# Will this change to a Trainium2 kernel pass its check?

The kernel runs 3 model parts in a row (loftr, citri, dsdec) on the 8 cores of one Trainium2 chip. It is written with Tile and Bass and kept as a source tree under src/, which a build step joins into one file. The check builds it, runs it in the instruction-level simulator with the race detector on, and compares the outputs with a reference. The source before the change passes.

## The change

~~~diff
--- a/src/citri/conv.py
+++ b/src/citri/conv.py
@@ -1,13 +1,7 @@
 from src.citri.config import CONV_N, FIRST, OWN_IN, OWN_OUT, TAPS
 from src.common.ops import OP, spread
 BANKS = (0, 1, 7)
-def diagonals(k, n, b):
-    k.nc.vector.wait_ge(k.act, n.act)
-    k.nc.vector.wait_ge(k.pool, 2)
-    for j in range(TAPS):
-        k.nc.vector.tensor_scalar(k.a.diag[:, b, j, :], k.a.ident[:], k.a.vc2[:, j * 8 + b:j * 8 + b + 1], None, OP.mult).then_inc(k.dve, 1)
-    return n._replace(dve=n.dve + TAPS)
-def diagonals_on_pool(k, n, blocks, act):
+def diagonals(k, n, blocks, act):
     k.nc.gpsimd.wait_ge(k.act, act)
     for b in blocks:
         taps = k.a.vc2[:, 0:88].rearrange("p (j b) -> p j b", b=8)[:, :, b]
@@ -16,17 +10,15 @@
     return n._replace(pool=n.pool + len(blocks))
 def edges(k, n):
     nc, a = k.nc, k.a
-    nc.gpsimd.wait_ge(k.act, n.act)
-    nc.gpsimd.wait_ge(k.dve, n.dve)
+    for engine, sem, first, m, e in ((nc.vector, k.dve, 128, 5, 2), (nc.gpsimd, k.pool, 122, 6, 3)):
+        engine.wait_ge(k.act, n.act)
+        engine.wait_ge(k.dve, n.dve)
+        engine.tensor_scalar(a.y0c[:, :, first:first + m], a.y0c[:, :, first:first + m], a.edge[:, e:e + 1], None, OP.mult).then_inc(sem, 1)
     at = 0
     for first, m in (*OWN_IN, (150, 32)):
         nc.gpsimd.tensor_copy(a.y0o[:, :, at:at + m], a.y0c[:, :, first:first + m]).then_inc(k.pool, 1)
         at += m
-    nc.vector.wait_ge(k.act, n.act)
-    nc.vector.wait_ge(k.dve, n.dve)
-    for first, m, e in ((128, 5, 2), (122, 6, 3)):
-        nc.vector.tensor_scalar(a.y0c[:, :, first:first + m], a.y0c[:, :, first:first + m], a.edge[:, e:e + 1], None, OP.mult).then_inc(k.dve, 1)
-    return n._replace(dve=n.dve + 2, pool=n.pool + 3)
+    return n._replace(dve=n.dve + 1, pool=n.pool + 4)
 def run(k, n):
     nc, a = k.nc, k.a
     for b in range(8):
--- a/src/citri/load.py
+++ b/src/citri/load.py
@@ -1,5 +1,5 @@
 from src.common import consts, stream
-WUP, WDOWN, WSQ, WEX = 6, (10, 11, 14, 15), 12, 13
+WUP, WDOWN, WSQ, WEX = 4, (8, 9, 12, 13), 10, 11
 PIECES = ((0, 6), (6, 8), (8, 12), (12, 16))
 def second(k, start, counts):
     a, ins = k.a, k.ins
@@ -13,7 +13,8 @@
     consts.rows(k.nc.gpsimd, k.small[2], k.a.vr2b, [k.ins["citri_" + v] for v in ("g_a0", "b_a0", "b_up0", "b_down0", "b_sq0", "b_ex0", "ls0")])
 def taps(k, n):
     k.nc.tensor.wait_ge(k.small[1], 16)
-    return consts.turn(k, n, k.a.vr2, 88, 6, k.a.vc2[:, 0:88])
+    k.nc.tensor.wait_ge(k.act, n.act)
+    return consts.turn(k, n, k.a.vr2, 88, 0, k.a.vc2[:, 0:88])
 def columns(k, n):
     k.nc.tensor.wait_ge(k.small[2], 112)
     n = consts.turn(k, n, k.a.vr2b, 57, 2, k.a.vc2[:, 88:145])
--- a/src/citri/norm.py
+++ b/src/citri/norm.py
@@ -1,6 +1,6 @@
 from src.citri import conv
 from src.citri.config import VEC
-from src.common import norms
+from src.common import consts, norms
 def run(k, n, pe):
     nc, a = k.nc, k.a
     for i, (engine, copy, sem) in enumerate(((nc.scalar, nc.scalar.copy, k.act), (nc.vector, nc.vector.tensor_copy, k.dve), (nc.scalar, nc.scalar.copy, k.act))):
@@ -8,13 +8,16 @@
         for src, b, c, m in conv.parts(a, i):
             copy(a.ub[:, b, c], src).then_inc(sem, 1)
     n = n._replace(act=n.act + 4, dve=n.dve + 2)
+    consts.warm(k, 2, 8)
     nc.tensor.wait_ge(k.act, n.act)
     nc.tensor.wait_ge(k.dve, n.dve)
     n = norms.mean(k, n, a.ones10[:], 2, 128, [a.ub[:, b, :] for b in range(8)], a.mu2[:])
+    consts.warm(k, 6, 24)
     spans = (slice(0, 3), slice(3, 6), slice(6, 8))
     n = norms.center(k, n, [(src, a.c2[:, b, c], a.mu2[:, c], m) for i in range(3) for src, b, c, m in conv.parts(a, i)],
                      [(a.c2[:, s, :], a.c2q[:, s, :], 2 * i + 2) for i, s in enumerate(spans)])
     n = norms.deviation(k, n, a.ones10[:], 3, 128, [(a.c2q[:, b, :], n.act - 2 + b // 3) for b in range(8)], a.eps[:, 1:2], a.rs3[:])
+    consts.warm(k, 6, 18)
     g, s = VEC["g_a"], VEC["b_a"]
     return norms.scale(k, n, a.c2, a.rs3[:], a.h3, ((0, 1, 2, 3), (4, 5, 6, 7)), a.vc2[:, g:g + 8], a.vc2[:, s:s + 8])
 
--- a/src/common/arena.py
+++ b/src/common/arena.py
@@ -12,8 +12,8 @@
     return out, base
 CONST = [
     ("ident", [128, 128], BF), ("ones5", [128, 128], BF), ("ones10", [128, 128], BF), ("ones11", [128, 128], BF),
-    ("onesrow", [1, 512], BF), ("edge", [128, 4], F32), ("eps", [128, 2], F32), ("brow", [1, 4, 512], BF),
-    ("vr1", [36, 128], BF), ("vc1", [128, 36], F32), ("vr2", [88, 128], BF), ("vr2b", [57, 128], BF), ("vc2", [128, 145], F32),
+    ("e0", [128, 182], BF), ("edge", [128, 4], F32), ("eps", [128, 2], F32), ("brow", [128, 4, 512], BF),
+    ("vr1", [8, 128], BF), ("vr1b", [20, 128], BF), ("vc1", [128, 28], F32), ("vr2", [88, 128], BF), ("vr2b", [57, 128], BF), ("vc2", [128, 145], F32),
     ("vr3", [32, 128], BF), ("vc3", [128, 32], F32), ("turn", [64, 64], BF), ("gc", [6, 512], BF), ("cs", [64, 2], F32), ("csb", [64, 2], BF),
 ]
 ACT1 = [
--- a/src/common/consts.py
+++ b/src/common/consts.py
@@ -4,16 +4,23 @@
 from src.loftr.config import ROWS
 def fixed(k, n):
     nc, a = k.nc, k.a
-    for t, v in ((a.ones5[:], 1 / 512), (a.onesrow[:], 1.0), (a.eps[:, 0:1], 1e-5), (a.eps[:, 1:2], 1e-6), (a.ones10[:], 1 / 1024), (a.ones11[:], 1 / 2048)):
+    for t, v in ((a.ones5[:], 1 / 512), (a.brow[:], 0.0), (a.e0[:], 0.0)):
+        nc.vector.memset(t, v).then_inc(k.dve, 1)
+    nc.vector.wait_ge(k.dve, n.dve + 3)
+    for t, v in ((a.e0[0:1, :], 1.0), (a.eps[:, 0:1], 1e-5), (a.eps[:, 1:2], 1e-6)):
         nc.vector.memset(t, v).then_inc(k.dve, 1)
     nc.gpsimd.memset(a.ident[:], 0.0).then_inc(k.pool, 1)
     nc.gpsimd.wait_ge(k.pool, n.pool + 1)
     nc.gpsimd.affine_select(out=a.ident[:], in_=a.ident[:], compare_op=OP.not_equal, fill=1.0, base=0, pattern=[[-1, 128]], channel_multiplier=1).then_inc(k.pool, 1)
     return n._replace(dve=n.dve + 6, pool=n.pool + 2)
-def warm(k, count):
+def means(k, n):
+    for t, v in ((k.a.ones10[:], 1 / 1024), (k.a.ones11[:], 1 / 2048)):
+        k.nc.vector.memset(t, v).then_inc(k.dve, 1)
+    return n._replace(dve=n.dve + 2)
+def warm(k, bank, count):
     for i in range(count):
-        k.nc.tensor.matmul(k.a.f32(3)[:, 0:128], k.a.ones5[:], k.a.ones5[:], start=True, stop=True)
-def edges(k, pid):
+        k.nc.tensor.matmul(k.a.f32(bank)[:, 0:128], k.a.ones5[:], k.a.ones5[:], start=True, stop=True)
+def edges(k, engine, pid):
     table = np.ones((8, 128, 4), np.float32)
     own = np.zeros(256, np.float32)
     for first, count, before, after in ROWS:
@@ -22,7 +29,7 @@
     table[0, :, 2] = 0
     table[7, :, 3] = 0
     masks = k.nc.inline_tensor(table, name="masks")
-    k.nc.scalar.dma_start(out=k.a.edge[:], in_=masks[bass.ds(pid, 1), :, :].rearrange("o p f -> (o p) f")).then_inc(k.small[4], 16)
+    engine.dma_start(out=k.a.edge[:], in_=masks[bass.ds(pid, 1), :, :].rearrange("o p f -> (o p) f")).then_inc(k.small[4], 16)
 def rows(engine, sem, tile, vectors):
     at = 0
     for v in vectors:
--- a/src/common/kernel.py
+++ b/src/common/kernel.py
@@ -9,7 +9,7 @@
         self.a = Arena(tc.nc)
         self.pe, self.act, self.dve, self.pool = (tc.alloc_semaphore(f"at_{n}") for n in Counts._fields)
         self.ring = [tc.alloc_semaphore(f"ring{i}") for i in range(RING)]
-        self.small = [tc.alloc_semaphore(f"small{i}") for i in range(8)]
+        self.small = [tc.alloc_semaphore(f"small{i}") for i in range(11)]
         self.fin = [tc.alloc_semaphore(f"fin{i}") for i in range(9)]
         self.mark = [tc.alloc_semaphore(f"mark{i}") for i in range(8)]
 def close(k, n, fin):
--- a/src/dsdec/load.py
+++ b/src/dsdec/load.py
@@ -1,6 +1,6 @@
 from src.common import consts
 from src.common.ops import OP
-WQ, WKV, WUK, LAT, ROT, WGATE, WUV, WO, WUP, WDOWN = 16, 17, 18, 19, 22, 23, 24, 28, 29, 30
+WQ, WKV, WUK, LAT, ROT, WGATE, WUV, WO, WUP, WDOWN = 14, 15, 16, 17, 20, 21, 22, 26, 27, 28
 def vectors(k):
     a, ins, pool = k.a, k.ins, k.nc.gpsimd
     consts.rows(pool, k.small[3], a.vr3, [ins["dsdec_g_a"], ins["dsdec_g_m"]])
--- a/src/loftr/kv.py
+++ b/src/loftr/kv.py
@@ -1,41 +1,36 @@
-from src.common import stream
 from src.common.ops import AF, OP
 from src.loftr.config import TILES
-from src.loftr.load import WK, WV
-def project(k, n):
+KEYS, VALUES = (2, 3), (6, 7)
+def project(k, n, t, h):
     nc, a = k.nc, k.a
-    nc.tensor.wait_ge(k.dve, 2)
-    for i, (w, load, row, bank) in enumerate(((a.wk, WK, 0, 2), (a.wv, WV, 1, 4))):
-        for t, (first, m) in enumerate(TILES):
-            out = a.f32(bank + t)[:m, :]
-            nc.tensor.matmul(out, a.onesrow[0:1, 0:m], a.brow[0:1, row, :], start=True, stop=False)
-            if i == t == 0:
-                nc.tensor.wait_ge(k.act, n.act)
-                nc.tensor.wait_ge(k.dve, n.dve)
-            if t == 0:
-                stream.wait(nc.tensor, k, load)
-            for b in range(4):
-                ins = nc.tensor.matmul(out, a.hT[:, b, first:first + m], w[:, b, :], start=False, stop=b == 3)
-            ins.then_inc(k.pe, 1)
-    return n._replace(pe=n.pe + 4)
-def activate(k, n):
+    first, m = TILES[t]
+    for i, (w, sem, bank) in enumerate(((a.wk, k.small[8], KEYS[t]), (a.wv, k.small[9], VALUES[t]))):
+        out = a.f32(bank)[:m, :]
+        nc.tensor.wait_ge(sem, 32)
+        nc.tensor.matmul(out, a.e0[:, 0:m], a.brow[:, i, :], start=True, stop=False)
+        for b in range(4):
+            if i == 0:
+                nc.tensor.wait_ge(*((k.act, h.act - (5, 1)[t] + b) if b < 2 else (k.dve, h.dve - (4, 1)[t] + b - 2)))
+            ins = nc.tensor.matmul(out, a.hT[:, b, first:first + m], w[:, b, :], start=False, stop=b == 3)
+        ins.then_inc(k.pe, 1)
+    return n._replace(pe=n.pe + 2)
+def activate(k, n, pe):
     nc, a = k.nc, k.a
     nc.vector.wait_ge(k.small[4], 16)
     nc.scalar.wait_ge(k.small[4], 16)
     for t, (first, m) in enumerate(TILES):
         nc.vector.tensor_copy(a.vv[:m, t, :, 64:65], a.edge[:m, t:t + 1].unsqueeze(1).broadcast_to([m, 4, 1])).then_inc(k.dve, 1)
     for t, (first, m) in enumerate(TILES):
-        nc.vector.wait_ge(k.pe, n.pe - 3 + t)
-        nc.vector.tensor_scalar(a.neg[:m, t, :], a.f32(2 + t)[:m, :], 0.0, None, OP.min).then_inc(k.dve, 1)
-    for t, (first, m) in enumerate(TILES):
-        p = a.f32(2 + t)[:m, :]
-        nc.scalar.wait_ge(k.dve, n.dve + 3 + t)
+        p = a.f32(KEYS[t])[:m, :]
+        nc.vector.wait_ge(k.pe, pe[t] - 1)
+        nc.vector.tensor_scalar(a.neg[:m, t, :], p, 0.0, None, OP.min).then_inc(k.dve, 1)
+        nc.scalar.wait_ge(k.dve, n.dve + 2 * t + 3)
         nc.scalar.activation(out=a.ek[:m, t, :], in_=a.neg[:m, t, :], func=AF.Exp).then_inc(k.act, 1)
         nc.vector.wait_ge(k.act, n.act + 3 * t + 1)
         nc.vector.scalar_tensor_tensor(a.kk[:m, t, :], p, 0.0, a.ek[:m, t, :], OP.max, OP.add).then_inc(k.dve, 1)
-        v = a.f32(4 + t)[:m, :].rearrange("p (g c) -> p g c", g=4)
+        v = a.f32(VALUES[t])[:m, :].rearrange("p (g c) -> p g c", g=4)
         mask = a.edge[:m, t:t + 1]
-        nc.scalar.wait_ge(k.pe, n.pe - 1 + t)
+        nc.scalar.wait_ge(k.pe, pe[t])
         nc.scalar.activation(out=a.vv[:m, t, :, 0:64], in_=v[:, :, 0:64], func=AF.Copy, scale=mask).then_inc(k.act, 1)
         nc.scalar.activation(out=a.vv[:m, t, :, 65:129], in_=v[:, :, 64:128], func=AF.Copy, scale=mask).then_inc(k.act, 1)
     return n._replace(act=n.act + 6, dve=n.dve + 6)
--- a/src/loftr/load.py
+++ b/src/loftr/load.py
@@ -1,29 +1,31 @@
 import concourse.bass as bass
 from src.common import consts, stream
-WK, WV, WQ, WO, WMUP, WMDOWN = range(6)
-def weights(k, names):
+WQ, WO, WMUP, WMDOWN = range(4)
+def weights(k, *names):
     tiles = dict(w_k=k.a.wk, w_v=k.a.wv, w_q=k.a.wq, w_o=k.a.wo, w_mup=k.a.wmup, w_mdown=k.a.wmdown)
     return [(tiles[name][:], k.ins["loftr_" + name].rearrange("(b p) c -> p b c", p=128), ()) for name in names]
 def start(k):
-    a, ins = k.a, k.ins
-    x, pid = ins["loftr_x"], k.nc.scalar.partition_id()
+    a, ins, sp, act = k.a, k.ins, k.nc.sync, k.nc.scalar
+    x, pid = ins["loftr_x"], sp.partition_id()
+    def bias(engine, sem, i, name):
+        engine.dma_start(out=a.brow[0:1, i, :], in_=ins["loftr_" + name].rearrange("(o c) -> o c", o=1)).then_inc(sem, 16)
     for at, tile, first, n in ((pid * 116 + 90, 0, 0, 128), ((pid * 12 + 91) % 96, 1, 0, 5), (pid * 12, 1, 5, 17), (pid * 32 + 1024, 1, 22, 32)):
-        k.nc.scalar.dma_start(out=a.x[first:first + n, tile, :], in_=x[bass.ds(at, n), :]).then_inc(k.small[5 + tile], 16)
-    consts.edges(k, pid)
-    sp, sem = k.nc.sync, k.small[0]
-    def bias(i, name):
-        sp.dma_start(out=a.brow[0:1, i, :], in_=ins["loftr_" + name].rearrange("(o c) -> o c", o=1)).then_inc(sem, 16)
-    stream.run(k, WK, weights(k, ["w_k"]))
-    consts.rows(sp, sem, a.vr1, [ins["loftr_g_a"], ins["loftr_b_a"]])
-    bias(0, "b_k")
-    bias(1, "b_v")
-    stream.run(k, WV, weights(k, ["w_v"]))
-    bias(2, "b_q")
-    consts.rows(sp, sem, a.vr1[8:], [ins["loftr_" + v] for v in ("g_m", "b_m", "b_mup", "b_mdown")])
-    bias(3, "b_o")
-    stream.run(k, WQ, weights(k, ["w_q", "w_o", "w_mup", "w_mdown"]))
+        sp.dma_start(out=a.x[first:first + n, tile, :], in_=x[bass.ds(at, n), :]).then_inc(k.small[5 + tile], 16)
+    consts.edges(k, sp, pid)
+    consts.rows(act, k.small[0], a.vr1, [ins["loftr_g_a"], ins["loftr_b_a"]])
+    act.wait_ge(k.dve, 2)
+    for i, (sem, w, b) in enumerate(((k.small[8], "w_k", "b_k"), (k.small[9], "w_v", "b_v"))):
+        ((out, src, _),) = weights(k, w)
+        act.dma_start(out=out, in_=src).then_inc(sem, 16)
+        bias(act, sem, i, b)
+    act.preload_act_table_set("natural_log_exp_and_others")
+    sp.wait_ge(k.dve, 2)
+    bias(sp, k.small[7], 2, "b_q")
+    bias(sp, k.small[7], 3, "b_o")
+    stream.run(k, WQ, weights(k, "w_q"))
+    consts.rows(sp, k.small[7], a.vr1b, [ins["loftr_" + v] for v in ("g_m", "b_m", "b_mup", "b_mdown")])
+    stream.run(k, WO, weights(k, "w_o", "w_mup", "w_mdown"))
 def columns(k, n):
-    k.nc.tensor.wait_ge(k.small[0], 160)
-    k.nc.tensor.wait_ge(k.pool, 2)
-    return consts.turn(k, n, k.a.vr1, 28, 7, k.a.vc1[:, 0:28])
+    k.nc.tensor.wait_ge(k.small[7], 96)
+    return consts.turn(k, n, k.a.vr1b, 20, 6, k.a.vc1[:, 8:28])
 
--- a/src/loftr/mlp.py
+++ b/src/loftr/mlp.py
@@ -1,4 +1,4 @@
-from src.common import norms, stream
+from src.common import consts, norms, stream
 from src.common.ops import AF, OP
 from src.loftr.config import NP, VEC
 from src.loftr.load import WMDOWN, WMUP
@@ -10,12 +10,15 @@
     nc.scalar.wait_ge(k.pe, n.pe)
     nc.scalar.copy(a.x1b[:, 2:4, :], half[1]).then_inc(k.act, 1)
     n = n._replace(act=n.act + 1, dve=n.dve + 1)
+    consts.warm(k, 1, 6)
     nc.tensor.wait_ge(k.act, n.act)
     nc.tensor.wait_ge(k.dve, n.dve)
     n = norms.mean(k, n, a.ones5[:], 7, NP, [a.x1b[:, b, :] for b in range(4)], a.mu1[:])
+    consts.warm(k, 1, 16)
     n = norms.center(k, n, [(half[h], a.c1[:, 2 * h:2 * h + 2, :], a.mu1[:], 2) for h in range(2)],
                      [(a.c1[:, 2 * h:2 * h + 2, :], a.c1q[:, 2 * h:2 * h + 2, :], h + 1) for h in range(2)])
     n = norms.deviation(k, n, a.ones5[:], 0, NP, [(a.c1q[:, b, :], n.act - 1 + b // 2) for b in range(4)], a.eps[:, 0:1], a.rs2[:])
+    consts.warm(k, 1, 16)
     return norms.scale(k, n, a.c1, a.rs2[:], a.h2, ((0, 1), (2, 3)), a.vc1[:, VEC["g_m"]:VEC["g_m"] + 4], a.vc1[:, VEC["b_m"]:VEC["b_m"] + 4])
 def up(k, n):
     nc, a = k.nc, k.a
@@ -35,6 +38,7 @@
 def down(k, n):
     nc, a = k.nc, k.a
     stream.wait(nc.tensor, k, WMDOWN)
+    nc.scalar.preload_act_table_set("natural_log_exp_and_others")
     for o in range(4):
         at = (o % 2) * NP
         out = a.f32(5 + o // 2)[:, at:at + NP]
--- a/src/loftr/norm.py
+++ b/src/loftr/norm.py
@@ -1,33 +1,51 @@
+from src.common import consts
 from src.common.ops import AF, OP
-from src.loftr.config import NP, TILES, VEC
+from src.loftr.config import TILES, VEC
 def run(k, n):
     nc, a = k.nc, k.a
-    for t, (first, m) in enumerate(TILES):
+    g, s = VEC["g_a"], VEC["b_a"]
+    def stats(t, m):
+        at = n.dve + 3 * t
         nc.vector.wait_ge(k.small[5 + t], (16, 48)[t])
         nc.vector.bn_stats(out=a.st1[:m, t, :], in_=a.x[:m, t, :]).then_inc(k.dve, 1)
-        nc.vector.wait_ge(k.dve, n.dve + 2 * t + 1)
+        nc.vector.wait_ge(k.dve, at + 1)
         nc.vector.bn_aggr(out=a.mv1[:m, t, :], in_=a.st1[:m, t, :]).then_inc(k.dve, 1)
-    for t, (first, m) in enumerate(TILES):
-        nc.scalar.wait_ge(k.dve, n.dve + 2 * t + 2)
+        nc.scalar.wait_ge(k.dve, at + 2)
         nc.scalar.activation(out=a.rs1[:m, t:t + 1], in_=a.mv1[:m, t, 1:2], func=AF.Ln, bias=a.eps[:m, 0:1]).then_inc(k.act, 1)
-        nc.scalar.wait_ge(k.act, n.act + 2 * t + 1)
+        nc.scalar.wait_ge(k.act, n.act + 5 * t + 1)
         nc.scalar.activation(out=a.rs1[:m, t:t + 1], in_=a.rs1[:m, t:t + 1], func=AF.Exp, scale=-0.5).then_inc(k.act, 1)
-        nc.vector.wait_ge(k.act, n.act + 2 * t + 2)
+    def rows(t, m):
+        nc.vector.wait_ge(k.act, n.act + 5 * t + 2)
         nc.vector.tensor_scalar(a.xh[:m, t, :], a.x[:m, t, :], a.mv1[:m, t, 0:1], a.rs1[:m, t:t + 1], OP.subtract, OP.mult).then_inc(k.dve, 1)
-        nc.tensor.wait_ge(k.dve, n.dve + 5 + t)
+        nc.tensor.wait_ge(k.dve, n.dve + 5 * t + 3)
         for b in range(4):
-            at = (b % 2) * NP + first
-            ins = nc.tensor.transpose(a.bf(b // 2)[:, at:at + m], a.xh[:m, t, b * 128:b * 128 + 128], a.ident[:m, :m])
+            ins = nc.tensor.transpose(a.bf(4 * t + b // 2)[:, b % 2 * 128:b % 2 * 128 + m], a.xh[:m, t, b * 128:b * 128 + 128], a.ident[:m, :m])
         ins.then_inc(k.pe, 1)
-    g, s = VEC["g_a"], VEC["b_a"]
+    def blocks(t, first, m, half):
+        for b in (2 * half, 2 * half + 1):
+            src = a.bf(4 * t + half)[:, b % 2 * 128:b % 2 * 128 + m]
+            out, gain, bias = a.hT[:, b, first:first + m], a.vc1[:, g + b:g + b + 1], a.vc1[:, s + b:s + b + 1]
+            if half == 0:
+                nc.scalar.activation(out=out, in_=src, func=AF.Identity, scale=gain, bias=bias).then_inc(k.act, 1)
+            else:
+                nc.vector.tensor_scalar(out, src, gain, bias, OP.mult, OP.add).then_inc(k.dve, 1)
+    (f0, m0), (f1, m1) = TILES
+    stats(0, m0)
+    nc.tensor.wait_ge(k.small[0], 32)
+    nc.tensor.wait_ge(k.pool, 2)
+    consts.turn(k, n, a.vr1, 8, 7, a.vc1[:, 0:8])
+    rows(0, m0)
     nc.scalar.wait_ge(k.pe, n.pe + 2)
+    nc.scalar.wait_ge(k.act, n.act + 3)
+    blocks(0, f0, m0, 0)
+    stats(1, m1)
     nc.vector.wait_ge(k.pe, n.pe + 2)
-    nc.vector.wait_ge(k.act, n.act)
-    for b in range(4):
-        src = a.bf(b // 2)[:, (b % 2) * NP:(b % 2) * NP + NP]
-        if b < 2:
-            nc.scalar.activation(out=a.hT[:, b, :], in_=src, func=AF.Identity, scale=a.vc1[:, g + b:g + b + 1], bias=a.vc1[:, s + b:s + b + 1]).then_inc(k.act, 1)
-        else:
-            nc.vector.tensor_scalar(a.hT[:, b, :], src, a.vc1[:, g + b:g + b + 1], a.vc1[:, s + b:s + b + 1], OP.mult, OP.add).then_inc(k.dve, 1)
-    return n._replace(pe=n.pe + 2, act=n.act + 6, dve=n.dve + 8)
+    nc.vector.wait_ge(k.act, n.act + 3)
+    blocks(0, f0, m0, 1)
+    rows(1, m1)
+    nc.scalar.wait_ge(k.pe, n.pe + 3)
+    blocks(1, f1, m1, 0)
+    nc.vector.wait_ge(k.pe, n.pe + 3)
+    blocks(1, f1, m1, 1)
+    return n._replace(pe=n.pe + 3, act=n.act + 9, dve=n.dve + 10)
 
--- a/src/loftr/oproj.py
+++ b/src/loftr/oproj.py
@@ -10,7 +10,7 @@
         c = slice(b * 128, b * 128 + 128)
         for t, (first, m) in enumerate(TILES):
             add(b, a.x[:m, t, c], a.ident[:m, :m], start=b % 2 == 0 and t == 0, cols=slice(first, first + m))
-        add(b, a.brow[0:1, 3, c], a.onesrow[0:1, 0:NP])
+        add(b, a.brow[:, 3, c], a.e0[:])
     stream.wait(nc.tensor, k, WO)
     for h in range(2):
         nc.tensor.wait_ge(k.dve, n.dve - 1 + h)
--- a/src/loftr/query.py
+++ b/src/loftr/query.py
@@ -5,22 +5,23 @@
 def project(k, n):
     nc, a = k.nc, k.a
     stream.wait(nc.tensor, k, WQ)
+    nc.tensor.wait_ge(k.small[7], 96)
     for h in range(2):
         for b in (2 * h, 2 * h + 1):
-            out = a.f32(6 + h)[:, (b % 2) * NP:(b % 2) * NP + NP]
-            nc.tensor.matmul(out, a.brow[0:1, 2, b * 128:b * 128 + 128], a.onesrow[0:1, 0:NP], start=True, stop=False)
+            out = a.f32(4 + h)[:, (b % 2) * NP:(b % 2) * NP + NP]
+            nc.tensor.matmul(out, a.brow[:, 2, b * 128:b * 128 + 128], a.e0[:], start=True, stop=False)
             for i in range(4):
                 ins = nc.tensor.matmul(out, a.wq[:, i, b * 128:b * 128 + 128], a.hT[:, i, :], start=False, stop=i == 3)
         ins.then_inc(k.pe, 1)
     for h in range(2):
         nc.vector.wait_ge(k.pe, n.pe + h + 1)
-        nc.vector.tensor_scalar(a.neg[:, h, 0:2 * NP], a.f32(6 + h)[:, 0:2 * NP], 0.0, None, OP.min).then_inc(k.dve, 1)
+        nc.vector.tensor_scalar(a.neg[:, h, 0:2 * NP], a.f32(4 + h)[:, 0:2 * NP], 0.0, None, OP.min).then_inc(k.dve, 1)
     for h in range(2):
         ek = a.ek[:, h, 0:2 * NP]
         nc.scalar.wait_ge(k.dve, n.dve + h + 1)
         nc.scalar.activation(out=ek, in_=a.neg[:, h, 0:2 * NP], func=AF.Exp).then_inc(k.act, 1)
         nc.vector.wait_ge(k.act, n.act + h + 1)
-        nc.vector.scalar_tensor_tensor(a.qT[:, 2 * h:2 * h + 2, :].rearrange("p b c -> p (b c)"), a.f32(6 + h)[:, 0:2 * NP], 0.0, ek, OP.max, OP.add).then_inc(k.dve, 1)
+        nc.vector.scalar_tensor_tensor(a.qT[:, 2 * h:2 * h + 2, :].rearrange("p b c -> p (b c)"), a.f32(4 + h)[:, 0:2 * NP], 0.0, ek, OP.max, OP.add).then_inc(k.dve, 1)
     return n._replace(pe=n.pe + 2, act=n.act + 2, dve=n.dve + 4)
 def mix(k, n):
     nc, a = k.nc, k.a
--- a/src/schedule.py
+++ b/src/schedule.py
@@ -15,36 +15,34 @@
     done |= {(k.mark[m], value): k.a.pick(name, "") for m, value, name in ready}
     return k.tc.tile_critical(name=f"section{i}", done=done)
 def first(k):
-    with section(k, 0, "01234567", "ident ones5 ones10 ones11 onesrow eps edge x vr1 brow vc1 xh st1 mv1 rs1 hT neg ek kk vv qT sn sd wk wv wq wo wmup wmdown "
+    with section(k, 0, "01234567", "ident ones5 ones10 ones11 e0 eps edge x vr1 vr1b brow vc1 xh st1 mv1 rs1 hT neg ek kk vv qT sn sd wk wv wq wo wmup wmdown "
                  "vr2 vr2b vc2 gl diag vr3 gc csb", (0, 4, "ssend")):
         load.start(k)
-        k.nc.scalar.preload_act_table_set("natural_log_exp_and_others")
         n = consts.fixed(k, START)
         k.nc.tensor.wait_ge(k.dve, 1)
-        consts.warm(k, 36)
+        consts.warm(k, 3, 60)
         load2.vectors(k)
         load3.vectors(k)
-        n = load.columns(k, n)
+        n = h = norm.run(k, n)
+        n = t0 = kv.project(k, n, 0, h)
         n = taps = load2.taps(k, n)
-        n = norm.run(k, n)
-        n = kv.project(k, n)
-        n = conv.diagonals(k, n, 1)
-        n = kv.activate(k, n)
+        n = t1 = kv.project(k, n, 1, h)
+        n = kv.activate(k, n, (t0.pe, t1.pe))
         n = kv.state(k, n, k.mark[0])
         n = query.project(k, n)
         n = load2.columns(k, n)
-        n = conv.diagonals(k, n, 2)
+        n = load.columns(k, n)
+        n = consts.means(k, n)
         n = state.blank(k, n)
-        n = conv.diagonals_on_pool(k, n, (0,), taps.act)
-        k.nc.tensor.wait_ge(k.dve, n.dve - 11)
-        consts.warm(k, 24)
+        n = conv.diagonals(k, n, (0, 1), taps.act)
+        consts.warm(k, 3, 24)
         close(k, n, k.fin[0])
     return n
 def second(k, n):
-    with section(k, 1, "01234567", "ident onesrow eps edge sall sn sd qT neg mixT x brow wo x1b mu1 c1 c1q rs2 h2 vc1 vc2 diag wmup hid1 wmdown wup wdown wsq wex y0c y0o ones5 "
+    with section(k, 1, "01234567", "ident e0 ones5 eps edge sall sn sd qT neg mixT x brow wo x1b mu1 c1 c1q rs2 h2 vc1 vc2 diag wmup hid1 wmdown wup wdown wsq wex y0c y0o "
                  "vr3 vc3 csb cs turn"):
         n = load3.columns(k, n)
-        n = conv.diagonals_on_pool(k, n, (3, 4, 5, 6), 0)
+        n = conv.diagonals(k, n, range(2, 8), 0)
         n = t = state.total(k, n)
         n = query.mix(k, n)
         q = n
@@ -52,14 +50,13 @@
         n = mlp.norm(k, n)
         n = u = mlp.up(k, n)
         n = load3.turn(k, n)
-        n = conv.diagonals(k, n, 7)
         n = mlp.down(k, n)
         stream.run(k, load2.WUP, load2.second(k, t.pe, (q.pe, o.pe, u.pe, n.pe)))
         n = conv.edges(k, n)
         close(k, n, k.fin[1])
     return n
 def third(k, n):
-    with section(k, 2, "01234567", "ident eps diag y0c y0o y0r ub mu2 ones10 c2 c2q rs3 h3 vc2 wup hid2 wdown yT ysum ysb wsq wq3 wkv wuk wukT lat latT qs qpad",
+    with section(k, 2, "01234567", "ident eps diag y0c y0o y0r ub mu2 ones10 c2 c2q rs3 h3 vc2 wup hid2 wdown yT ysum ysb wsq wq3 wkv wuk wukT lat latT qs qpad ones5",
                  (1, 3, "e2s")):
         n = c = conv.run(k, n)
         n = t = out.turn(k, n)
~~~

## Review

The diff renumbers the stream pieces, moves conv.diagonals to Pool, adds warm matmuls into banks 1, 2, 3 and 6, and reorders the first section. From the src/schedule.py hunk: which sections hold which tiles and banks, what do the done markers name, and what follows the third section's start?

~~~text
$ cat -n src/schedule.py | sed -n '1,80p'
1	from src.citri import conv, ffn, gate
2	from src.citri import load as load2
3	from src.citri import norm as norm2
4	from src.citri import out as out2
5	from src.common import consts, exchange, softmax, stream
6	from src.common.kernel import CLOSERS, START, close
7	from src.dsdec import attend, cache, final, latent
8	from src.dsdec import ffn as ffn3
9	from src.dsdec import load as load3
10	from src.dsdec import query as query3
11	from src.dsdec.config import SCALE
12	from src.loftr import kv, load, mlp, norm, oproj, out, query, state
13	def section(k, i, banks, names, *ready):
14	    done = {(k.fin[i], CLOSERS): k.a.pick(names, banks)}
15	    done |= {(k.mark[m], value): k.a.pick(name, "") for m, value, name in ready}
16	    return k.tc.tile_critical(name=f"section{i}", done=done)
17	def first(k):
18	    with section(k, 0, "01234567", "ident ones5 ones10 ones11 onesrow eps edge x vr1 brow vc1 xh st1 mv1 rs1 hT neg ek kk vv qT sn sd wk wv wq wo wmup wmdown "
19	                 "vr2 vr2b vc2 gl diag vr3 gc csb", (0, 4, "ssend")):
20	        load.start(k)
21	        k.nc.scalar.preload_act_table_set("natural_log_exp_and_others")
22	        n = consts.fixed(k, START)
23	        k.nc.tensor.wait_ge(k.dve, 1)
24	        consts.warm(k, 36)
25	        load2.vectors(k)
26	        load3.vectors(k)
27	        n = load.columns(k, n)
28	        n = taps = load2.taps(k, n)
29	        n = norm.run(k, n)
30	        n = kv.project(k, n)
31	        n = conv.diagonals(k, n, 1)
32	        n = kv.activate(k, n)
33	        n = kv.state(k, n, k.mark[0])
34	        n = query.project(k, n)
35	        n = load2.columns(k, n)
36	        n = conv.diagonals(k, n, 2)
37	        n = state.blank(k, n)
38	        n = conv.diagonals_on_pool(k, n, (0,), taps.act)
39	        k.nc.tensor.wait_ge(k.dve, n.dve - 11)
40	        consts.warm(k, 24)
41	        close(k, n, k.fin[0])
42	    return n
43	def second(k, n):
44	    with section(k, 1, "01234567", "ident onesrow eps edge sall sn sd qT neg mixT x brow wo x1b mu1 c1 c1q rs2 h2 vc1 vc2 diag wmup hid1 wmdown wup wdown wsq wex y0c y0o ones5 "
45	                 "vr3 vc3 csb cs turn"):
46	        n = load3.columns(k, n)
47	        n = conv.diagonals_on_pool(k, n, (3, 4, 5, 6), 0)
48	        n = t = state.total(k, n)
49	        n = query.mix(k, n)
50	        q = n
51	        n = o = oproj.run(k, n)
52	        n = mlp.norm(k, n)
53	        n = u = mlp.up(k, n)
54	        n = load3.turn(k, n)
55	        n = conv.diagonals(k, n, 7)
56	        n = mlp.down(k, n)
57	        stream.run(k, load2.WUP, load2.second(k, t.pe, (q.pe, o.pe, u.pe, n.pe)))
58	        n = conv.edges(k, n)
59	        close(k, n, k.fin[1])
60	    return n
61	def third(k, n):
62	    with section(k, 2, "01234567", "ident eps diag y0c y0o y0r ub mu2 ones10 c2 c2q rs3 h3 vc2 wup hid2 wdown yT ysum ysb wsq wq3 wkv wuk wukT lat latT qs qpad",
63	                 (1, 3, "e2s")):
64	        n = c = conv.run(k, n)
65	        n = t = out.turn(k, n)
66	        n = norm2.run(k, n, c.pe)
67	        n = load3.blank(k, n)
68	        n = ffn.up(k, n)
69	        stream.run(k, load3.WQ, load3.early(k))
70	        n = out.copy(k, n, t.pe)
71	        n = ffn.down(k, n)
72	        n = gate.squeeze(k, n, k.mark[1])
73	        n = cache.keys(k, n)
74	        n = cache.latents(k, n, 0, ((3, 5, 7), (4, 6, 1)), ((k.act, n.act), (k.dve, n.dve)))
75	        close(k, n, k.fin[2])
76	    return n
77	def fourth(k, n):
78	    with section(k, 3, "01234567", "ident eps e2r sq sqb vc2 gl wex x3f x3 yT y0o y1T y1r x3q xg vc3 r3 r3c ones10 wq3 wkv qn qr turn wukT lat rot latT rotT wgate wupg",
79	                 (2, 1, "kvs"), (3, 2, "qs")):
80	        n = e = gate.excite(k, n)
~~~

The lines showed sections 0 to 3, each with its tile list and banks, and marks 1 to 3 named in third and fourth; what follows line 80 was not shown. From the same file: which later sections use the tiles and piece numbers that the diff renumbers in src/dsdec/load.py?

~~~text
$ cat -n src/schedule.py | sed -n '80,135p'
80	        n = e = gate.excite(k, n)
81	        n = gate.forward(k, n)
82	        n = query3.norm(k, n)
83	        n = load3.pads(k, n)
84	        stream.run(k, load3.LAT + 2, load3.fourth(k, (k.pe, e.pe)))
85	        n = q = query3.project(k, n, k.mark[2])
86	        n = query3.absorb(k, n, k.mark[3])
87	        n = o = out2.own(k, n)
88	        n = cache.latents(k, n, 3, ((2, 3, 4), (5, 6, 0)), ((k.act, q.act), (k.dve, q.dve), (k.mark[2], 1), (k.mark[3], 2)))
89	        n = cache.rotary(k, n, (7, 3, 5))
90	        n = out2.turn(k, n, o.dve)
91	        close(k, n, k.fin[3])
92	    return n
93	def fifth(k, n):
94	    with section(k, 4, "01234567", "ident eps qall qpad kvall latn lsq gc krt turn latT rotT lat0 P smx PT lat ctxT wuv wo3 wupg fall", (4, 1, "mixs")) as here:
95	        n = final.blank(k, n)
96	        n = p = attend.pack(k, n)
97	        stream.run(k, load3.WUV, load3.fifth(k, (k.dve, p.dve)))
98	        k.nc.tensor.wait_ge(k.act, p.act)
99	        k.nc.tensor.wait_ge(k.dve, p.dve)
100	        n = latent.run(k, n, k.small[7])
101	        at = []
102	        for t in range(2):
103	            for s in (1, 0):
104	                if t == 0 and s == 0:
105	                    k.nc.tensor.wait_ge(k.dve, n.dve)
106	                n = attend.scores(k, n, t, s)
107	            at.append((n.pe, n.pe - 1))
108	        shifted = []
109	        for t in range(2):
110	            n = softmax.shift(k, n, attend.spans(k, t), k.a.smx[:, t, :], SCALE, at[t])
111	            shifted.append(n.dve)
112	        for t in range(2):
113	            n = w = attend.weights(k, n, t, shifted[t])
114	            n = d = softmax.divide(k, n, k.a.P[:, t, :], k.a.smx[:, t, :], w.act)
115	            n = attend.turn(k, n, t, d.dve)
116	        n = attend.context(k, n, k.small[7])
117	        n = attend.mix(k, n, k.mark[4])
118	        close(k, n, k.fin[4])
119	    return n, here
120	def run(k):
121	    n = first(k)
122	    state.gather(k)
123	    n = second(k, n)
124	    n = third(k, n)
125	    gate.gather(k)
126	    y0 = out.send(k)
127	    n = fourth(k, n)
128	    query3.scatter(k)
129	    y1 = out2.send(k)
130	    n, here = fifth(k, n)
131	    exchange.store(k, y0, k.outs[0], here)
132	    ffn3.gather_mix(k)
133	    with section(k, 5, "4", "wo3 mixall wdown3", (5, 1, "os")) as here:
134	        n = ffn3.oproj(k, n, k.mark[5])
135	        stream.run(k, load3.WDOWN, load3.down(k, (k.pe, n.pe)))
~~~

Lines 100 and 116 pass k.small[7] to latent.run and attend.context, while the diff now makes SP raise k.small[7] by 96 for the biases and vr1b. Across the whole of src/, which lines use k.small, and do the small[7] wait values in section 4 allow for that 96?

~~~text
$ grep -rnE 'small|def (run|context)\(k, n.*(sem|ready|load|lat)|wait_ge\((sem|own|ready|lat\w*), |then_inc\((sem|own|ready|lat\w*), ' src
src/citri/norm.py:9:            copy(a.ub[:, b, c], src).then_inc(sem, 1)
src/citri/load.py:12:    consts.rows(k.nc.gpsimd, k.small[1], k.a.vr2, [k.ins["citri_taps0"]])
src/citri/load.py:13:    consts.rows(k.nc.gpsimd, k.small[2], k.a.vr2b, [k.ins["citri_" + v] for v in ("g_a0", "b_a0", "b_up0", "b_down0", "b_sq0", "b_ex0", "ls0")])
src/citri/load.py:15:    k.nc.tensor.wait_ge(k.small[1], 16)
src/citri/load.py:18:    k.nc.tensor.wait_ge(k.small[2], 112)
src/schedule.py:100:        n = latent.run(k, n, k.small[7])
src/schedule.py:116:        n = attend.context(k, n, k.small[7])
src/common/stream.py:8:            sp.wait_ge(sem, value)
src/common/consts.py:25:    k.nc.scalar.dma_start(out=k.a.edge[:], in_=masks[bass.ds(pid, 1), :, :].rearrange("o p f -> (o p) f")).then_inc(k.small[4], 16)
src/common/consts.py:30:        engine.dma_start(out=tile[at:at + flat.shape[0], :], in_=flat).then_inc(sem, 16)
src/common/kernel.py:12:        self.small = [tc.alloc_semaphore(f"small{i}") for i in range(8)]
src/common/kernel.py:18:        engine.wait_ge(sem, count)
src/loftr/norm.py:6:        nc.vector.wait_ge(k.small[5 + t], (16, 48)[t])
src/loftr/kv.py:23:    nc.vector.wait_ge(k.small[4], 16)
src/loftr/kv.py:24:    nc.scalar.wait_ge(k.small[4], 16)
src/loftr/load.py:11:        k.nc.scalar.dma_start(out=a.x[first:first + n, tile, :], in_=x[bass.ds(at, n), :]).then_inc(k.small[5 + tile], 16)
src/loftr/load.py:13:    sp, sem = k.nc.sync, k.small[0]
src/loftr/load.py:15:        sp.dma_start(out=a.brow[0:1, i, :], in_=ins["loftr_" + name].rearrange("(o c) -> o c", o=1)).then_inc(sem, 16)
src/loftr/load.py:26:    k.nc.tensor.wait_ge(k.small[0], 160)
src/dsdec/final.py:22:        copy(a.y2r[:, h * 1024:h * 1024 + 1024], a.bf(h)[0:48, :]).then_inc(sem, 1)
src/dsdec/cache.py:16:        nc.tensor.wait_ge(sem, value)
src/dsdec/cache.py:32:                copy(a.latT[:, b, 2 * h:2 * h + 2, at:at + 256], src[:, :, s * 256:s * 256 + 256]).then_inc(sem, 1)
src/dsdec/attend.py:8:        copy(k.a.qpad[:].rearrange("p c b (r h) -> p h c b r", h=2)[:, h, :, :, 0:8], src).then_inc(sem, 1)
src/dsdec/attend.py:33:    copy(a.PT[:, t, 0:4, :].rearrange("p j c -> p (j c)"), bank[:, 0:384]).then_inc(sem, 1)
src/dsdec/attend.py:34:    copy(a.PT[0:1, t, 4, :], bank[0:1, 384:480]).then_inc(sem, 1)
src/dsdec/attend.py:52:        copy(a.ctxT[:, 2 * h:2 * h + 2, :].rearrange("p c n -> p (c n)"), a.f32(h)[:, 0:192]).then_inc(sem, 1)
src/dsdec/load.py:6:    consts.rows(pool, k.small[3], a.vr3, [ins["dsdec_g_a"], ins["dsdec_g_m"]])
src/dsdec/load.py:7:    pool.dma_start(out=a.gc[:], in_=ins["dsdec_g_c"].rearrange("(o c) -> o c", o=1).broadcast_to([6, 512])).then_inc(k.small[3], 16)
src/dsdec/load.py:10:            pool.dma_start(out=a.csb[32 * h:32 * h + 32, i:i + 1], in_=ins[name].rearrange("o c -> c o")).then_inc(k.small[3], 16)
src/dsdec/load.py:12:    k.nc.tensor.wait_ge(k.small[3], 112)
src/dsdec/load.py:20:    nc.vector.wait_ge(k.small[3], 112)
~~~

The complete list of k.small lines puts k.small[7] on schedule.py 100 and 116 before the change; the functions taking it were not matched. From line 100: what does latent.run do with that semaphore argument, which engine raises it, which waits, to what value, and for which data?

~~~text
$ cat -n src/dsdec/latent.py | sed -n '1,50p'
1	from src.common.ops import AF, OP
2	from src.dsdec.config import NEW
3	def run(k, n, sent):
4	    nc, a = k.nc, k.a
5	    kv = a.kvall[:].rearrange("b r c -> b (r c)")
6	    nc.scalar.activation(out=a.latn[:, 0:512], in_=kv[:, 0:512], func=AF.Square, accum_out=a.lsq[:, 0:1]).then_inc(k.act, 1)
7	    nc.scalar.wait_ge(k.act, n.act + 1)
8	    nc.scalar.activation(out=a.lsq[:, 1:2], in_=a.lsq[:, 0:1], func=AF.Ln, scale=1 / 512, bias=a.eps[0:6, 1:2]).then_inc(k.act, 1)
9	    nc.scalar.wait_ge(k.act, n.act + 2)
10	    nc.scalar.activation(out=a.lsq[:, 2:3], in_=a.lsq[:, 1:2], func=AF.Exp, scale=-0.5).then_inc(k.act, 1)
11	    nc.vector.wait_ge(k.act, n.act + 3)
12	    nc.vector.scalar_tensor_tensor(a.latn[:, 0:512], kv[:, 0:512], a.lsq[:, 2:3], a.gc[:], OP.mult, OP.mult).then_inc(k.dve, 1)
13	    nc.scalar.wait_ge(k.dve, n.dve + 1)
14	    nc.scalar.dma_start(out=a.lat0[:], in_=a.latn[:, 0:512]).then_inc(sent, 16)
15	    nc.tensor.transpose(a.bf(0)[0:64, 24:30], kv[:, 512:576], a.ident[0:6, 0:6])
16	    nc.tensor.wait_ge(k.dve, n.dve + 1)
17	    for c in range(4):
18	        ins = nc.tensor.transpose(a.bf(0)[:, c * 6:c * 6 + 6], a.latn[:, c * 128:c * 128 + 128], a.ident[0:6, 0:6])
19	    ins.then_inc(k.pe, 1)
20	    nc.vector.wait_ge(k.pe, n.pe + 1)
21	    nc.vector.tensor_copy(a.krt[:], a.bf(0)[0:64, 24:30]).then_inc(k.dve, 1)
22	    nc.tensor.wait_ge(k.dve, n.dve + 2)
23	    nc.tensor.matmul(a.f32(1)[0:64, 0:6], a.turn[:], a.krt[:], start=True, stop=True).then_inc(k.pe, 1)
24	    nc.vector.tensor_copy(a.latT[:, :, :, NEW], a.bf(0)[:, 0:24].rearrange("p (c b) -> p b c", c=4)).then_inc(k.dve, 1)
25	    nc.vector.wait_ge(k.pe, n.pe + 2)
26	    nc.vector.tensor_copy(a.rotT[:, :, NEW], a.f32(1)[0:64, 0:6]).then_inc(k.dve, 1)
27	    return n._replace(pe=n.pe + 2, act=n.act + 3, dve=n.dve + 4)
~~~

The grep matched attend.py lines 8, 33, 34 and 52 but no line in it that waits on k.small[7] by its argument name. From schedule.py line 116: what does attend.context wait for on that semaphore, to what value, and which data does the wait guard?

~~~text
$ cat -n src/dsdec/attend.py | sed -n '1,60p'
1	from src.common import softmax, stream
2	from src.dsdec.config import NEW, PAST, SCALE, SPANS
3	from src.dsdec.load import WUV
4	BANKS = ((4, 5), (6, 7))
5	def pack(k, n):
6	    for h, (copy, sem) in enumerate(((k.nc.vector.tensor_copy, k.dve), (k.nc.scalar.copy, k.act))):
7	        src = k.a.qall[:].rearrange("p r (c h) b -> p h c b r", h=2)[:, h]
8	        copy(k.a.qpad[:].rearrange("p c b (r h) -> p h c b r", h=2)[:, h, :, :, 0:8], src).then_inc(sem, 1)
9	    return n._replace(act=n.act + 1, dve=n.dve + 1)
10	def spans(k, t):
11	    return [k.a.f32(BANKS[t][s])[0:96, 0:m] for s, (at, m) in enumerate(SPANS)]
12	def scores(k, n, t, s):
13	    nc, a = k.nc, k.a
14	    at, m = SPANS[s]
15	    for c in range(5):
16	        for i in range(3):
17	            b, p = 3 * t + i, 128 if c < 4 else 64
18	            keys = a.latT[:, b, c, at:at + m] if c < 4 else a.rotT[:, b, at:at + m]
19	            ins = nc.tensor.matmul(a.f32(BANKS[t][s])[32 * i:32 * i + 32, 0:m], a.qpad[0:p, c, b, :], keys, start=c == 0, stop=c == 4)
20	    ins.then_inc(k.pe, 1)
21	    return n._replace(pe=n.pe + 1)
22	def weights(k, n, t, dve):
23	    return softmax.powers(k, n, spans(k, t), [k.a.P[:, t, at:at + m] for at, m in SPANS], k.a.smx[:, t, :], SCALE, dve)
24	def turn(k, n, t, dve):
25	    nc, a = k.nc, k.a
26	    bank = a.bf(2 + t)
27	    nc.tensor.wait_ge(k.dve, dve)
28	    for j, at in enumerate(PAST):
29	        nc.tensor.transpose(bank[:, j * 96:j * 96 + 96], a.P[:, t, at:at + 128], a.ident[0:96, 0:96])
30	    nc.tensor.transpose(bank[0:1, 384:480], a.P[:, t, NEW:NEW + 1], a.ident[0:96, 0:96]).then_inc(k.pe, 1)
31	    engine, copy, sem = ((nc.vector, nc.vector.tensor_copy, k.dve), (nc.scalar, nc.scalar.copy, k.act))[t]
32	    engine.wait_ge(k.pe, n.pe + 1)
33	    copy(a.PT[:, t, 0:4, :].rearrange("p j c -> p (j c)"), bank[:, 0:384]).then_inc(sem, 1)
34	    copy(a.PT[0:1, t, 4, :], bank[0:1, 384:480]).then_inc(sem, 1)
35	    return n._replace(pe=n.pe + 1, **({"act": n.act + 2} if t else {"dve": n.dve + 2}))
36	def context(k, n, new):
37	    nc, a = k.nc, k.a
38	    nc.tensor.wait_ge(new, 16)
39	    for t in range(2):
40	        nc.tensor.wait_ge(k.act if t else k.dve, n.act if t else n.dve)
41	        for c in range(4):
42	            for i in range(3):
43	                b, col = 3 * t + i, slice(32 * i, 32 * i + 16)
44	                out = a.f32(c // 2)[:, (c % 2) * 96 + b * 16:(c % 2) * 96 + b * 16 + 16]
45	                for j in range(4):
46	                    nc.tensor.matmul(out, a.lat[:, b, j, c * 128:c * 128 + 128], a.PT[:, t, j, col], start=j == 0, stop=False)
47	                ins = nc.tensor.matmul(out, a.lat0[0:1, b, c * 128:c * 128 + 128], a.PT[0:1, t, 4, col], start=False, stop=True)
48	            if t and c % 2:
49	                ins.then_inc(k.pe, 1)
50	    for h, (engine, copy, sem) in enumerate(((nc.scalar, nc.scalar.copy, k.act), (nc.vector, nc.vector.tensor_copy, k.dve))):
51	        engine.wait_ge(k.pe, n.pe + h + 1)
52	        copy(a.ctxT[:, 2 * h:2 * h + 2, :].rearrange("p c n -> p (c n)"), a.f32(h)[:, 0:192]).then_inc(sem, 1)
53	    return n._replace(pe=n.pe + 2, act=n.act + 1, dve=n.dve + 1)
54	def mix(k, n, mark):
55	    nc, a = k.nc, k.a
56	    for b in range(4):
57	        stream.wait(nc.tensor, k, WUV + b)
58	    nc.tensor.wait_ge(k.act, n.act)
59	    nc.tensor.wait_ge(k.dve, n.dve)
60	    for h in range(16):
~~~

Context waits for 16 on small[7], latent line 14 raises it after lat0's store, and the diff gives small[7] 96 earlier, so line 38 can pass before lat0 is written; line 47 reads lat0. Which files of the library state how the detector classifies a wait and unordered accesses?

~~~text
$ grep -rnE '[Ss]emaphore.?[Rr]ace|[Dd]ata.?[Rr]ace|SemRace|race.detect|RaceDetect' lib/concourse
(library or docs, not printed)
~~~

The results pointed to lib/concourse/race_detector.pyi, where line 42 declares a class SemaphoreRace derived from RaceCondition. From that file, starting at the module head: what makes the detector raise each of the two, and does a wait at 16 on a count already at 96 count as a semaphore race?

~~~text
$ cat -n lib/concourse/race_detector.pyi | sed -n '1,80p'
(library or docs, not printed)
~~~

That file declares SemaphoreRace and PsumBankConflict as kinds of RaceCondition; its lines 41 to 49 give no rule for the first, so the question stays open. From the class name: which pages in docs/ say when a semaphore race is raised rather than a memory race?

~~~text
$ grep -rnE 'SemaphoreRace|[Ss]emaphore race|semaphore.*(race|unordered|not ordered)|same semaphore|several (engines|queues).*semaphore|increments? .*(ambiguous|order)' docs
(library or docs, not printed)
~~~

The docs lines that were found did not state the detector's rule. The mismatched wait on small[7] is open as a data race on lat0 or a semaphore race. From the SemaphoreRace class in race_detector.pyi: where does the library name it or describe the updates that may satisfy a wait?

~~~text
$ grep -rnE 'SemaphoreRace|semaphore races?\b|satisf[a-z]+ (the|a|this) wait|wait (can|could|may) be (met|satisfied)|(concurrent|unordered|racing) (semaphore|increment|update)' lib/concourse
(library or docs, not printed)
~~~

The lines found by that grep give no rule for the semaphore race, so the class of that wait stays open. The other hazards: the warm banks 1, 2, 3 and 6 (3 was warm's bank before the change too) over live PSUM, and lat0's guards. From the lat0 name and the warm hunks: which lines of src/ touch lat0, or take PSUM banks 1, 2, 3 or 6 directly?

~~~text
$ grep -rnE 'lat0|(f32|bf)\((1|2|3|6|[a-z0-9 ]+[+] [a-z].*)\)|BANKS? =|sem_clear|\.clear\(|(turn|mean|deviation)\(k, n, a?[^)]*, [0-9], ' src
src/citri/norm.py:13:    n = norms.mean(k, n, a.ones10[:], 2, 128, [a.ub[:, b, :] for b in range(8)], a.mu2[:])
src/citri/norm.py:17:    n = norms.deviation(k, n, a.ones10[:], 3, 128, [(a.c2q[:, b, :], n.act - 2 + b // 3) for b in range(8)], a.eps[:, 1:2], a.rs3[:])
src/citri/gate.py:31:        ins = nc.tensor.matmul(a.f32(1)[:, o:o + 1], a.wex[:, o * 128:o * 128 + 128], a.sqb[:], start=True, stop=True)
src/citri/gate.py:34:    nc.vector.tensor_tensor(a.gl[:, 1, :], a.f32(1)[:, 0:8], a.vc2[:, VEC["b_ex"]:VEC["b_ex"] + 8], OP.add).then_inc(k.dve, 1)
src/citri/conv.py:3:BANKS = (0, 1, 7)
src/citri/ffn.py:25:        out = a.f32(4 + o % 4)[:, 0:128]
src/citri/load.py:16:    return consts.turn(k, n, k.a.vr2, 88, 6, k.a.vc2[:, 0:88])
src/citri/load.py:19:    n = consts.turn(k, n, k.a.vr2b, 57, 2, k.a.vc2[:, 88:145])
src/citri/out.py:12:        ins = nc.tensor.transpose(a.bf(1)[:, b * 128:b * 128 + 128], a.y1T[:, b, :], a.ident[:])
src/citri/out.py:15:    nc.scalar.copy(a.y1r[:], a.bf(1)).then_inc(k.act, 1)
src/schedule.py:94:    with section(k, 4, "01234567", "ident eps qall qpad kvall latn lsq gc krt turn latT rotT lat0 P smx PT lat ctxT wuv wo3 wupg fall", (4, 1, "mixs")) as here:
src/common/arena.py:3:BANKS = 8
src/common/arena.py:36:    ("kvs", [48, 72], BF), ("kvall", [6, 8, 72], BF), ("latn", [6, 576], BF), ("lsq", [6, 4], F32), ("lat0", [1, 6, 512], BF), ("krt", [64, 6], BF),
src/common/consts.py:15:        k.nc.tensor.matmul(k.a.f32(3)[:, 0:128], k.a.ones5[:], k.a.ones5[:], start=True, stop=True)
src/loftr/query.py:10:            out = a.f32(6 + h)[:, (b % 2) * NP:(b % 2) * NP + NP]
src/loftr/query.py:17:        nc.vector.tensor_scalar(a.neg[:, h, 0:2 * NP], a.f32(6 + h)[:, 0:2 * NP], 0.0, None, OP.min).then_inc(k.dve, 1)
src/loftr/query.py:23:        nc.vector.scalar_tensor_tensor(a.qT[:, 2 * h:2 * h + 2, :].rearrange("p b c -> p (b c)"), a.f32(6 + h)[:, 0:2 * NP], 0.0, ek, OP.max, OP.add).then_inc(k.dve, 1)
src/loftr/query.py:33:                ins = nc.tensor.matmul(a.f32(bank + h)[:, (g % 2) * NP:(g % 2) * NP + NP], w[:, g, :], a.qT[:, g, :], start=True, stop=True)
src/loftr/query.py:37:        nc.scalar.activation(out=den, in_=a.f32(3 + h)[:, 0:2 * NP], func=AF.Ln, bias=a.eps[:, 1:2]).then_inc(k.act, 1)
src/loftr/query.py:42:        nc.vector.tensor_tensor(a.mixT[:, 2 * h:2 * h + 2, :].rearrange("p b c -> p (b c)"), a.f32(1 + h)[:, 0:2 * NP], den, OP.mult).then_inc(k.dve, 1)
src/loftr/kv.py:10:            out = a.f32(bank + t)[:m, :]
src/loftr/kv.py:29:        nc.vector.tensor_scalar(a.neg[:m, t, :], a.f32(2 + t)[:m, :], 0.0, None, OP.min).then_inc(k.dve, 1)
src/loftr/kv.py:31:        p = a.f32(2 + t)[:m, :]
src/loftr/kv.py:36:        v = a.f32(4 + t)[:m, :].rearrange("p (g c) -> p g c", g=4)
src/loftr/mlp.py:7:    half = [a.f32(5 + h)[:, 0:2 * NP].rearrange("p (b c) -> p b c", b=2) for h in range(2)]
src/loftr/mlp.py:15:    n = norms.mean(k, n, a.ones5[:], 7, NP, [a.x1b[:, b, :] for b in range(4)], a.mu1[:])
src/loftr/mlp.py:18:    n = norms.deviation(k, n, a.ones5[:], 0, NP, [(a.c1q[:, b, :], n.act - 1 + b // 2) for b in range(4)], a.eps[:, 0:1], a.rs2[:])
src/loftr/mlp.py:24:        out = a.f32(1 + o % 4)[:, 0:NP]
src/loftr/mlp.py:40:        out = a.f32(5 + o // 2)[:, at:at + NP]
src/loftr/mlp.py:50:        src = a.f32(5 + o // 2)[:, (o % 2) * NP:(o % 2) * NP + NP]
src/loftr/load.py:28:    return consts.turn(k, n, k.a.vr1, 28, 7, k.a.vc1[:, 0:28])
src/loftr/out.py:7:            ins = nc.tensor.transpose(a.bf(4 + t)[:m, b * 128:b * 128 + 128], a.y0o[:, b, t * 128:t * 128 + m], a.ident[:])
src/loftr/out.py:13:        k.nc.vector.tensor_copy(k.a.y0r[:m, t, :], k.a.bf(4 + t)[:m, 0:512]).then_inc(k.dve, 1)
src/loftr/oproj.py:8:        return nc.tensor.matmul(a.f32(5 + b // 2)[:, at + cols.start:at + cols.stop], w, x, start=start, stop=stop, skip_group_check=True)
src/dsdec/latent.py:14:    nc.scalar.dma_start(out=a.lat0[:], in_=a.latn[:, 0:512]).then_inc(sent, 16)
src/dsdec/latent.py:23:    nc.tensor.matmul(a.f32(1)[0:64, 0:6], a.turn[:], a.krt[:], start=True, stop=True).then_inc(k.pe, 1)
src/dsdec/latent.py:26:    nc.vector.tensor_copy(a.rotT[:, :, NEW], a.f32(1)[0:64, 0:6]).then_inc(k.dve, 1)
src/dsdec/query.py:15:        ins = nc.tensor.matmul(a.f32(2)[:, 0:48], a.ones10[:], a.x3q[:, b, :], start=b == 0, stop=b == 7)
src/dsdec/query.py:18:        ins = nc.tensor.matmul(a.f32(3)[0:48, 0:1], a.x3q[:, b, :], a.ones10[:, 0:1], start=b == 0, stop=b == 7)
src/dsdec/query.py:20:    for i, (out, src, m) in enumerate(((a.r3[:], a.f32(2)[:, 0:48], 128), (a.r3c[:], a.f32(3)[0:48, 0:1], 48))):
(49 lines in all)
~~~

The printed lat0 lines are the store at latent line 14, the tile list at schedule.py line 94 and the allocation at arena.py line 36; the listing prints 40 of 49 lines, and attend line 47, the read seen earlier, is not among them. Pending transposes use banks 4 and 5 in loftr/out.py. From kv.activate's reordered counts and the warm into bank 3: which counts and banks does src/loftr/state.py wait on?

~~~text
$ cat -n src/loftr/state.py | sed -n '1,50p'
1	from src.common import exchange
2	from src.common.ops import AF
3	def blank(k, n):
4	    k.nc.gpsimd.memset(k.a.sn[:], 0.0).then_inc(k.pool, 1)
5	    k.nc.gpsimd.memset(k.a.sd[:], 0.0).then_inc(k.pool, 1)
6	    return n._replace(pool=n.pool + 2)
7	def gather(k):
8	    exchange.broadcast(k.tc, (k.a.sall[:], k.a.ssend[:].rearrange("p g c -> p (g c)"), exchange.GATHER))
9	def total(k, n):
10	    nc, a = k.nc, k.a
11	    out = a.f32(0)[:, 0:260]
12	    for r in range(8):
13	        ins = nc.tensor.matmul(out, a.ident[:], a.sall[:, r, :], start=r == 0, stop=r == 7)
14	    ins.then_inc(k.pe, 1)
15	    p = out.rearrange("p (g c) -> p g c", g=4)
16	    nc.scalar.wait_ge(k.pe, n.pe + 1)
17	    nc.vector.wait_ge(k.pe, n.pe + 1)
18	    nc.scalar.activation(out=a.sd[0:64, :, 0:64], in_=p[0:64, :, 64:65].broadcast_to([64, 4, 64]), func=AF.Copy).then_inc(k.act, 1)
19	    nc.vector.tensor_copy(a.sd[64:128, :, 64:128], p[64:128, :, 0:1].broadcast_to([64, 4, 64])).then_inc(k.dve, 1)
20	    nc.scalar.activation(out=a.sn[0:64, :, 0:64], in_=p[0:64, :, 0:64], func=AF.Copy).then_inc(k.act, 1)
21	    nc.vector.tensor_copy(a.sn[64:128, :, 64:128], p[64:128, :, 1:65]).then_inc(k.dve, 1)
22	    return n._replace(pe=n.pe + 1, act=n.act + 2, dve=n.dve + 2)
~~~

The piece numbers fall by two throughout the diff, and no lines have yet shown how a piece maps to a ring semaphore. From stream.run and stream.wait in the diff: does src/common/stream.py derive its waits from the piece number so that a uniform shift stays consistent?

~~~text
$ cat -n src/common/stream.py | sed -n '1,30p'
1	from src.common.kernel import RING
2	def run(k, first, loads):
3	    sp = k.nc.sync
4	    for i, (out, src, credits) in enumerate(loads, first):
5	        if i >= RING:
6	            sp.wait_ge(k.ring[i % RING], 16 * (i // RING))
7	        for sem, value in credits:
8	            sp.wait_ge(sem, value)
9	        sp.dma_start(out=out, in_=src).then_inc(k.ring[i % RING], 16)
10	def wait(engine, k, i):
11	    engine.wait_ge(k.ring[i % RING], 16 * (i // RING + 1))
~~~

stream.py lines 5 to 11 derive both waits from the piece number, so the shift is consistent. state.py has no kv.state, so its waits and banks stay open. small[7] is the decisive hazard, with no detector rule seen for its class. Does the check fail on lat0 as a data race?

## Verdict

1. The change makes SP raise k.small[7] for b_q, b_o and four vr1b vectors: 16 x 6 = 96. PE waits for 96 in loftr query.project and load.columns. schedule.py lines 100 and 116 still pass small[7] to latent.run and attend.context.
2. Before, the grep over src/ showed no other use of small[7] than those two lines (small[5 + t] reaches 5 and 6). Thus attend line 38, wait 16, meant that the lat0 store of latent line 14 was complete.
3. Now the count is already 96, so line 38 passes at once. PE reads lat0 at attend line 47 while ACT's DMA may still write it. The waits on act and dve in line 40 cover no completion of that DMA. This weighs most: data race. The detector may call it a semaphore race instead; no rule was seen.
4. Piece numbers: stream.py lines 5 to 11 derive the waits from the number, so the shift by two closes.
5. Norm and kv counts: in the diff, hT's ACT counts 4, 5, 8, 9 and DVE counts 6, 7, 9, 10 match the waits in project. Closed.
6. Warm banks: mlp halves use 5 and 6 and warm uses 1; pending transposes use 4 and 5 and warm uses 2 and 6. No clash seen.
7. Open: kv.state's waits before warm(3), conv.run's waits and OWN_IN against the edge columns; weighed as less likely.

Forecast: data race.

## The check

~~~text
tile_stack_loftr_citri_dsdec.py: 34 modules, 1348 lines
E   concourse.bass_interp.WorkerRaceCondition: Worker process crashed during simulation: 2 (exit code 1), 3 (exit code 1), 4 (exit code 1), 5 (exit code 1), 6 (exit code 1), 7 (exit code 1), 8 (exit code 1)
E   Worker 2 raised bass_rust.RaceCondition: Single-core race (core 1)
E   READ(timed_kernel/lat0_152) without proper synchronization with prior op WRITE(timed_kernel/lat0_152) that updates small7 to 112, but this READ only waited on small7 >= 96. The prior op is SDMA packets on HWDGE queue of Activation (qActDynamicHW) engines 0,1,2,3,4,5 (#6 on engine 0).
E   Prior Instruction I-2572 : ACT DMACopy wait:S[DMAHOSTGEN0_88]>=16 out=[dt.bfloat16@timed_kernel/lat0_152_set:[[3072, 1], [512, 6], [1, 512]]] in=[dt.bfloat16@timed_kernel/latn_150_set:[[576, 6], [1, 1], [1, 512]]] queue=qActDynamicHW mode=Copy oob_is_err=True cce_op=AluOpType.bypass single_packet=False ant_dge_precooked=False  update:S[small7]+=16 layer=timed_kernel
E   Current Instruction I-2701 :  PE Matmult wait:S[mark0]>=4 out=[dt.float32@bank0_set:[[512, 128], [1, 16]]] in=[dt.bfloat16@timed_kernel/PT_156_set+384:[[960, 1], [1, 16]], dt.bfloat16@timed_kernel/lat0_152_set:[[3072, 1], [1, 128]]] start_tensor_calc=False stop_tensor_calc=True tile_size=(32, 128) tile_position=(0, 0)  layer=timed_kernel
E   Prior WRITE AP: PhysicalAccessPattern(ap=[[3072, 1], [512, 6], [1, 512]], offset=0, dtype=dt.bfloat16, dynamic_ap_info=None, memref='timed_kernel/lat0_152', memsetref='timed_kernel/lat0_152_set', shape_register=None, bass_ap=None)
E   Current READ AP: PhysicalAccessPattern(ap=[[3072, 1], [1, 128]], offset=0, dtype=dt.bfloat16, dynamic_ap_info=None, memref='timed_kernel/lat0_152', memsetref='timed_kernel/lat0_152_set', shape_register=None, bass_ap=None)
E   Shadow view of prior WRITE:1554
E   Shadow view of current READ:1663
E   Prior Instruction Traceback:
E     File "test_sim_stack_loftr_citri_dsdec.py", line 1161, in test_tile_stack_loftr_citri_dsdec
E       _rtest()
E     File "test_sim_stack_loftr_citri_dsdec.py", line 867, in test_tile_stack_loftr_citri_dsdec
E       _ret = tile_stack_loftr_citri_dsdec_kernel(tc, ins, outs)
E     File "src/main.py:8, in tile_stack_loftr_citri_dsdec_kernel
E       schedule__run(common_kernel__Kernel(tc, ins, outs))
E     File "src/schedule.py:127, in schedule__run
E       n, here = schedule__fifth(k, n)
E     File "src/schedule.py:97, in schedule__fifth
E       n = dsdec_latent__run(k, n, k.small[7])
E     File "src/dsdec/latent.py:14, in dsdec_latent__run
E       nc.scalar.dma_start(out=a.lat0[:], in_=a.latn[:, 0:512]).then_inc(sent, 16)
E   Current Instruction Traceback:
E     File "test_sim_stack_loftr_citri_dsdec.py", line 1161, in test_tile_stack_loftr_citri_dsdec
E       _rtest()
E     File "test_sim_stack_loftr_citri_dsdec.py", line 867, in test_tile_stack_loftr_citri_dsdec
E       _ret = tile_stack_loftr_citri_dsdec_kernel(tc, ins, outs)
E     File "src/main.py:8, in tile_stack_loftr_citri_dsdec_kernel
E       schedule__run(common_kernel__Kernel(tc, ins, outs))
E     File "src/schedule.py:127, in schedule__run
E       n, here = schedule__fifth(k, n)
E     File "src/schedule.py:113, in schedule__fifth
E       n = dsdec_attend__context(k, n, k.small[7])
E     File "src/dsdec/attend.py:47, in dsdec_attend__context
E       ins = nc.tensor.matmul(out, a.lat0[0:1, b, c * 128:c * 128 + 128], a.PT[0:1, t, 4, col], start=False, stop=True)
E   caused by RuntimeError: in instruction I-2701: OpDebugInfo(OpDebugInfoData { op_name: None, tensorizer_id: None, filename: Some("tile_stack_loftr_citri_dsdec.py"), lineno: Some(611), bass_funcname: Some("dsdec_attend__context"), kernel_name: Some("test_tile_stack_loftr_citri_dsdec:timed_kernel"), 
E   (The other workers' errors are in this exception's `raised`, and on stderr.)
1 failed
~~~

## Finding the cause

The message shows the lat0 read at attend.py line 47 waited for small7 at 96 only, while ACT's DMA raises it to 112. From the diff's range(11) in kernel.py: which small indices does the changed src/ use, and is one of the eleven free for lat0?

~~~text
$ grep -rnE small src
src/citri/load.py:12:    consts.rows(k.nc.gpsimd, k.small[1], k.a.vr2, [k.ins["citri_taps0"]])
src/citri/load.py:13:    consts.rows(k.nc.gpsimd, k.small[2], k.a.vr2b, [k.ins["citri_" + v] for v in ("g_a0", "b_a0", "b_up0", "b_down0", "b_sq0", "b_ex0", "ls0")])
src/citri/load.py:15:    k.nc.tensor.wait_ge(k.small[1], 16)
src/citri/load.py:19:    k.nc.tensor.wait_ge(k.small[2], 112)
src/schedule.py:97:        n = latent.run(k, n, k.small[7])
src/schedule.py:113:        n = attend.context(k, n, k.small[7])
src/common/consts.py:32:    engine.dma_start(out=k.a.edge[:], in_=masks[bass.ds(pid, 1), :, :].rearrange("o p f -> (o p) f")).then_inc(k.small[4], 16)
src/common/kernel.py:12:        self.small = [tc.alloc_semaphore(f"small{i}") for i in range(11)]
src/loftr/norm.py:9:        nc.vector.wait_ge(k.small[5 + t], (16, 48)[t])
src/loftr/norm.py:34:    nc.tensor.wait_ge(k.small[0], 32)
src/loftr/query.py:8:    nc.tensor.wait_ge(k.small[7], 96)
src/loftr/kv.py:7:    for i, (w, sem, bank) in enumerate(((a.wk, k.small[8], KEYS[t]), (a.wv, k.small[9], VALUES[t]))):
src/loftr/kv.py:19:    nc.vector.wait_ge(k.small[4], 16)
src/loftr/kv.py:20:    nc.scalar.wait_ge(k.small[4], 16)
src/loftr/load.py:13:        sp.dma_start(out=a.x[first:first + n, tile, :], in_=x[bass.ds(at, n), :]).then_inc(k.small[5 + tile], 16)
src/loftr/load.py:15:    consts.rows(act, k.small[0], a.vr1, [ins["loftr_g_a"], ins["loftr_b_a"]])
src/loftr/load.py:17:    for i, (sem, w, b) in enumerate(((k.small[8], "w_k", "b_k"), (k.small[9], "w_v", "b_v"))):
src/loftr/load.py:23:    bias(sp, k.small[7], 2, "b_q")
src/loftr/load.py:24:    bias(sp, k.small[7], 3, "b_o")
src/loftr/load.py:26:    consts.rows(sp, k.small[7], a.vr1b, [ins["loftr_" + v] for v in ("g_m", "b_m", "b_mup", "b_mdown")])
src/loftr/load.py:29:    k.nc.tensor.wait_ge(k.small[7], 96)
src/dsdec/load.py:6:    consts.rows(pool, k.small[3], a.vr3, [ins["dsdec_g_a"], ins["dsdec_g_m"]])
src/dsdec/load.py:7:    pool.dma_start(out=a.gc[:], in_=ins["dsdec_g_c"].rearrange("(o c) -> o c", o=1).broadcast_to([6, 512])).then_inc(k.small[3], 16)
src/dsdec/load.py:10:            pool.dma_start(out=a.csb[32 * h:32 * h + 32, i:i + 1], in_=ins[name].rearrange("o c -> c o")).then_inc(k.small[3], 16)
src/dsdec/load.py:12:    k.nc.tensor.wait_ge(k.small[3], 112)
src/dsdec/load.py:20:    nc.vector.wait_ge(k.small[3], 112)
~~~

The list shows indices 0 to 9 in use, small[5 + t] and small[5 + tile] covering 5 and 6, and no line naming small[10], which kernel.py line 12 allocates. With latent.run and attend.context both moved to it, does the lat0 race go away?

The message names an unordered pair on lat0: ACT's DMA write from src/dsdec/latent.py line 14, which raises small7 to 112, and PE's matmul read at src/dsdec/attend.py line 47, which had waited on small7 for 96 only. The change put six DMAs on small[7] in src/loftr/load.py lines 23, 24 and 26 (16 x 6 = 96), and PE waits for these 96 in query.py line 8 and load.py line 29. src/schedule.py lines 97 and 113 still gave the same semaphore to latent.run and attend.context. The wait for 16 at attend.py line 38 was therefore already met in the first section, and nothing made PE wait for the lat0 store.

~~~diff
--- a/src/schedule.py
+++ b/src/schedule.py
@@ -94,7 +94,7 @@
         stream.run(k, load3.WUV, load3.fifth(k, (k.dve, p.dve)))
         k.nc.tensor.wait_ge(k.act, p.act)
         k.nc.tensor.wait_ge(k.dve, p.dve)
-        n = latent.run(k, n, k.small[7])
+        n = latent.run(k, n, k.small[10])
         at = []
         for t in range(2):
             for s in (1, 0):
@@ -110,7 +110,7 @@
             n = w = attend.weights(k, n, t, shifted[t])
             n = d = softmax.divide(k, n, k.a.P[:, t, :], k.a.smx[:, t, :], w.act)
             n = attend.turn(k, n, t, d.dve)
-        n = attend.context(k, n, k.small[7])
+        n = attend.context(k, n, k.small[10])
         n = attend.mix(k, n, k.mark[4])
         close(k, n, k.fin[4])
     return n, here
~~~

The check likely passes. The lat0 store raises small[10] from 0 to 16, the wait for 16 at attend.py line 38 then holds PE until that store is complete, and small[7] keeps its 96 for the bias and vr1b loads. Hazards elsewhere that were not read could still show.

~~~text
tile_stack_loftr_citri_dsdec.py: 34 modules, 1348 lines
Relative error of output 0 in the simulator: 2.847e-03
Relative error of output 1 in the simulator: 3.360e-03
Relative error of output 2 in the simulator: 4.694e-03
1 passed
~~~

The fix was run again with one part left out at a time (lines of the changed kernel):
- src/schedule.py:97: needed; without it: E   concourse.bass_interp.DeadlockException: Deadlock detected!
- src/schedule.py:113: needed; without it: E   concourse.bass_interp.WorkerRaceCondition: Worker process crashed during simulation: 2 (exit code 1), 3 (exit code 1), 4 (exit code 1), 5 (exit code 1), 6 (exit code 1), 7 (exit code 1), 8 (exit c

## Why

In src/loftr/load.py the change put six DMAs, 16 each, on small[7], and PE waits for their 96 in src/loftr/query.py and src/loftr/load.py. src/schedule.py still passed small[7] to latent.run and attend.context, so the wait for 16 at src/dsdec/attend.py line 38 was met before ACT's DMA at src/dsdec/latent.py line 14 wrote lat0 and raised small7 to 112. The check reported a RaceCondition: PE's read of lat0 at attend.py line 47 had waited on small7 for 96 only. Passing small[10] to both calls gave a pass; without line 113 a WorkerRaceCondition returned, without line 97 a deadlock. Here the wait for 16 held where the lat0 store alone raised the awaited semaphore, and failed where earlier loads had raised it to 96.

Read before the verdict: src/schedule.py:1-80, src/schedule.py:80-135, src/dsdec/latent.py:1-50, src/dsdec/attend.py:1-60, lib/concourse/race_detector.pyi:1-80, src/loftr/state.py:1-50, src/common/stream.py:1-30.
